# Will this change to a Trainium2 kernel pass its check?

The kernel runs 3 model parts in a row (tinystar, lstm, stablelm) on the 8 cores of one Trainium2 chip. It is written with Tile and Bass and kept as a source tree under src/, which a build step joins into one file. The check builds it, runs it in the instruction-level simulator with the race detector on, and compares the outputs with a reference. The source before the change passes.

## The change

~~~diff
--- a/src/duet.py
+++ b/src/duet.py
@@ -11,8 +11,12 @@
         self.own, self.vectors, self.ins = lanes.dma(), vectors, ins
     def turn(self, n):
         return lambda s: self.keys.turn(s, n)
-    def pump(self, n):
-        return lambda s: self.stream.pump(s, n)
+    def pump(self, n, behind=False):
+        def piece(s):
+            if behind:
+                s.sp.wait(s.dve, s.dve.n)
+            self.stream.pump(s, n)
+        return piece
     def drive(self, i, quarters, step=(0, 1)):
         return lambda s: cell.drive(s, self.arena, self.c, self.ls, i, quarters, step)
     def second_drive(self, s):
@@ -26,12 +30,16 @@
         return piece
     def own_inputs(self, s):
         project.own_columns(s, self.c, self.ls, s.dve)
-    def product(self, i):
-        return lambda s: project.product(s, self.arena, self.c, self.ls, i, 7)
-    def turned_rows(self, i):
-        return lambda s: project.turned(s, self.arena, self.c, self.ls, i, 7)
-    def first_rows(self, s):
-        project.first_rows(s, self.arena, self.c, self.ls, 6)
+    def own_rows(self, *steps):
+        def piece(s):
+            for n in steps:
+                project.rows(s, self.arena, self.c, self.ls, n, 7, s.act)
+        return piece
+    def first_rows(self, n):
+        def piece(s):
+            project.rows(s, self.arena, self.c, self.ls, n, 7, s.dve)
+            project.first_rows(s, self.arena, self.ls, n, 6)
+        return piece
     def statistics(self, s):
         heads.statistics(s, self.sl)
     def own_columns(self, s):
@@ -64,14 +72,14 @@
         low, high = (0, 1), (2, 3)
         return (
             (self.second_drive, self.pump(3), self.drive(1, low), self.turn(6)),
-            (self.drive(1, high), self.own_inputs, self.columns, self.pump(2), self.drive(2, low), self.turn(2), self.decode.prepare),
-            (self.product(0), self.drive(2, (2,)), self.first_rows, self.pump(2), self.drive(2, (3,)), self.turned_rows(0), self.turn(4)),
+            (self.drive(1, high), self.own_inputs, self.columns, self.pump(2), self.first_rows(0), self.drive(2, low), self.turn(2), self.decode.prepare),
+            (self.first_rows(1), self.pump(2, behind=True), self.drive(2, high), self.turn(4)),
             (self.statistics, self.drive(3, low + high)),
             (self.own_columns, self.pump(2), self.qkv(0), self.qkv(1), self.rotate),
-            (self.pump(4), self.queries, self.product(1), self.scores(0), self.turned_rows(1), self.rows(0)),
-            (self.pump(4), self.product(2), self.scores(1), self.scores(2), self.rows(1), self.weigh(0), self.weigh(1), self.rows(2), self.spread(0), self.spread(1)),
+            (self.pump(4), self.queries, self.own_rows(2, 3), self.scores(0), self.rows(0)),
+            (self.pump(4), self.own_rows(4, 5), self.scores(1), self.scores(2), self.rows(1), self.weigh(0), self.weigh(1), self.rows(2), self.spread(0), self.spread(1)),
             (self.scores(3), self.rows(3), self.weigh(2), self.weigh(3), self.qkv(2), self.mixed(0), self.mixed(1), self.spread(2),
-             self.taken(0), self.finished(0), self.spread(3), self.mixed(2), self.mixed(3)),
+             self.taken(0), self.finished(0), self.spread(3), self.own_rows(6), self.mixed(2), self.mixed(3)),
         )
     def sends(self):
         ls, sl, out = self.ls, self.sl, self.outputs
@@ -97,13 +105,10 @@
         with Section(lanes, "mix") as s:
             self.taken(1)(s)
             self.finished(1)(s)
-            self.turned_rows(2)(s)
-            self.product(3)(s)
+            self.own_rows(7)(s)
         for half in range(2):
             self.exchange.gather(sl.mixall[half][:].rearrange("p r u b -> p r (u b)"), sl.mixt[half][:].rearrange("p u b -> p (u b)"))
         output.run(lanes, arena, sl, 0)
-        with Section(lanes, "rows") as s:
-            self.turned_rows(3)(s)
         output.run(lanes, arena, sl, 1)
         rows = [outputs.rows(ls, i) for i in (2, 3)]
         last = [(sl.y2all[half][part], sl.y2[half][part], lambda r, half=half, part=part: sl.y2all[half][part, r, :], range(8))
--- a/src/lstm/load.py
+++ b/src/lstm/load.py
@@ -9,11 +9,12 @@
     return view[:, bass.ds(pid, 1)]
 def loads(ins, c, p):
     bias = ins["lstm_b_in"].rearrange("(o g c u) -> o g c u", o=1, g=4, c=8)
-    b_in = Load(p.b_in, *((p.b_in[0:1, q * P:(q + 1) * P], bias[:, q, bass.ds(c.pid, 1), :].rearrange("o c u -> o (c u)")) for q in range(4)))
+    b_row = own(c.pid, ins["lstm_b_o"].rearrange("(o c n) -> o c n", o=1, c=8)).rearrange("o c n -> o (c n)")
+    b_in = Load(p.b_in, *((p.b_in[0:1, q * P:(q + 1) * P], bias[:, q, bass.ds(c.pid, 1), :].rearrange("o c u -> o (c u)")) for q in range(4)),
+                (p.b_in[0:1, 4 * P:], b_row))
     c0 = own(c.pid, ins["lstm_c0"].rearrange("b (c u) -> b c u", c=8)).rearrange("b c u -> b (c u)")
-    b_row = own(c.pid, ins["lstm_b_o"].rearrange("(o c n) -> o c n", o=1, c=8)).rearrange("o c n -> o (c n)")
     w_own = own(c.pid, ins["lstm_w_o"].rearrange("(k p) (c u) -> p c k u", p=P, c=8)).rearrange("p c k u -> p (c k) u")
     h0 = [Load(t, (t[:], ins["lstm_h0"][:, i * HID // 2:(i + 1) * HID // 2])) for i, t in enumerate(p.h0)]
     return [gate_columns(c.pid, p.w_back, ins["lstm_w_back"]), gate_columns(c.pid, p.w_in, ins["lstm_w_in"]), *h0, Load(p.c0, (p.c0[:], c0)),
-            Load(p.b_row, (p.b_row[:], b_row)), b_in, Load(p.w_own, (p.w_own[:], w_own))]
+            b_in, Load(p.w_own, (p.w_own[:], w_own))]
 
--- a/src/lstm/plan.py
+++ b/src/lstm/plan.py
@@ -18,13 +18,12 @@
         self.gate = act.take("ls_gate", [P, 4, SEQS], F32)
         self.prod = act.take("ls_prod", [P, 2, SEQS], F32)
         self.xsend = act.take("ls_xsend", [P, STEPS, FT, PER], BF16)
-        self.yt = act.take("ls_yt", [P, 2, SEQS], BF16)
         self.y1 = [act.take(f"ls_y1{i}", [SEQS, 2, P], BF16) for i in range(4)]
         self.y0 = arena.region("act", skip=46080).take("y0", [P, FT * P], BF16)
         const = arena.region("const", skip=11 * 1024)
         self.w_own = const.take("ls_w_own", [P, KT, P], BF16)
-        self.b_in = const.take("ls_b_in", [P, 4 * P], BF16)
-        self.b_own = const.take("ls_b_own", [P, 1], F32)
+        self.b_in = const.take("ls_b_in", [P, 5 * P], BF16)
+        self.natural = const.take("ls_natural", [SEQS, SEQS], BF16)
         raw = arena.region("raw")
         self.w_in = raw.take("ls_w_in", [P, KT, 4 * P], BF16)
         self.w_back = raw.take("ls_w_back", [P, KT, 4 * P], BF16)
@@ -32,6 +31,5 @@
         self.h0 = [keys.take(f"ls_h0{i}", [SEQS, HID // 2], BF16) for i in range(2)]
         late = arena.region("ring", skip=62 * 1024)
         self.c0 = late.take("ls_c0", [SEQS, P], BF16)
-        self.b_row = late.take("ls_b_row", [1, P], BF16)
         self.first = late.take("ls_first", [P, P], BF16)
 
--- a/src/lstm/project.py
+++ b/src/lstm/project.py
@@ -1,44 +1,38 @@
 import concourse.bass as bass
 from src.common import moves
-from src.common.types import P, Act
+from src.common.types import P
 from src.lstm.config import AHEAD, FT, KT, PER, SEQS
+FIRST = (slice(0, SEQS), slice(SEQS, P))
 def own_columns(s, c, p, lane):
+    copy = s.lanes.nc.scalar.copy if lane is s.act else s.lanes.nc.vector.tensor_copy
     for i, n in enumerate(AHEAD):
         src = p.xt[i][:].rearrange("p r (n f b) -> p n f r b", f=FT, b=PER)[:, :, bass.ds(c.pid % FT, 1)]
         out = p.xown[:, i:i + n, :].rearrange("p n (f r b) -> p n f r b", f=1, r=8)
-        lane.mark((s.lanes.nc.scalar.copy if lane is s.act else s.lanes.nc.vector.tensor_copy)(out, src))
-    s.done(lane, p.xown, *p.xt)
-def product(s, arena, c, p, i, bank):
-    nc = s.lanes.nc
-    ps = arena.bank(bank)[:, 0:2 * SEQS]
+        lane.mark(copy(out, src))
+    lane.mark(copy(p.natural[:].rearrange("p (b r) -> p r b", r=8), c.ident[0:SEQS, 0:SEQS].rearrange("p (r b) -> p r b", r=8)))
+    s.done(lane, p.xown, p.natural, c.ident, *p.xt)
+def rows(s, arena, c, p, n, bank, lane):
+    nc, i, t = s.lanes.nc, *divmod(n, 2)
+    ps = arena.bank(bank)[0:SEQS, 0:P]
     s.claim(s.pe, bank)
     for k in range(KT):
-        nc.tensor.matmul(ps, lhsT=p.w_own[:, k, :], rhs=p.state[i][:, :, k, :], start=k == 0, stop=False)
-    last = nc.tensor.matmul(ps, lhsT=c.ident[:], rhs=p.xown[:, 2 * i:2 * i + 2, :], start=False, stop=True)
-    s.act.wait(s.pe, s.pe.mark(last))
-    s.claim(s.act, "yt read")
-    for t in range(2):
-        out, src = p.yt[:, t, :].rearrange("p (b r) -> p r b", r=8), ps[:, t * SEQS:(t + 1) * SEQS].rearrange("p (r b) -> p r b", r=8)
-        last = nc.scalar.activation(out, src, Act.Identity, bias=p.b_own[:, 0:1])
-    n = s.act.mark(last)
-    s.give(bank, s.act)
-    s.give("yt", s.act, n)
-    s.done(s.pe, p.w_own, p.state[i], p.xown, c.ident, arena.pairs[bank // 2])
-    s.done(s.act, p.yt, p.b_own, arena.pairs[bank // 2])
-def turned(s, arena, c, p, i, bank):
-    ps = arena.bank16(bank)[0:SEQS, 0:2 * P]
-    s.claim(s.pe, bank, "yt")
-    n = moves.turn(s, c, ps, [p.yt[:, t, :] for t in range(2)])
-    s.give("yt read", s.pe, n)
-    s.give(bank, s.act, moves.copy_after(s, s.act, p.y1[i][:].rearrange("p t u -> p (t u)"), ps, (s.pe, n)))
-    s.done(s.pe, p.yt, c.ident, arena.pairs[bank // 2])
-    s.hand(s.act, p.y1[i])
-    s.done(s.act, arena.pairs[bank // 2])
-def first_rows(s, arena, c, p, bank):
-    ps = arena.bank16(bank)[:, 0:P]
-    s.claim(s.pe, bank, "yt")
-    n = moves.turn(s, c, ps, [p.yt[:].rearrange("p t b -> p (t b)")[:, 0:P]])
-    s.give(bank, s.dve, moves.copy_after(s, s.dve, p.first[:], ps, (s.pe, n)))
-    s.done(s.pe, p.yt)
+        nc.tensor.matmul(ps, lhsT=p.state[i][:, t, k, :], rhs=p.w_own[:, k, :], start=k == 0, stop=False)
+    nc.tensor.matmul(ps, lhsT=p.xown[:, n, :], rhs=c.ident[:], start=False, stop=False)
+    k = s.pe.mark(nc.tensor.matmul(ps, lhsT=c.ones[:, 0:SEQS], rhs=p.b_in[:, 4 * P:], start=False, stop=True))
+    s.done(s.pe, p.w_own, p.state[i], p.xown, p.b_in, c.ident, c.ones, arena.pairs[bank // 2])
+    k = moves.copy_after(s, lane, p.y1[i][:, t, :], ps, (s.pe, k))
+    s.give(bank, lane, k)
+    s.give(("rows", n), lane, k)
+    s.hand(lane, p.y1[i])
+    s.done(lane, arena.pairs[bank // 2])
+def first_rows(s, arena, p, n, bank):
+    nc, part = s.lanes.nc, FIRST[n]
+    ps = arena.bank(bank)[part, 0:P]
+    s.claim(s.pe, bank, ("rows", n))
+    n = s.pe.mark(nc.tensor.matmul(ps, lhsT=p.natural[:, 0:part.stop - part.start], rhs=p.y1[0][:, n, :], start=True, stop=True))
+    s.give(bank, s.dve, moves.copy_after(s, s.dve, p.first[part, :], ps, (s.pe, n)))
+    s.hand(s.pe, p.y1[0])
+    s.done(s.pe, p.natural, arena.pairs[bank // 2])
     s.hand(s.dve, p.first)
+    s.done(s.dve, arena.pairs[bank // 2])
 
--- a/src/lstm/start.py
+++ b/src/lstm/start.py
@@ -29,12 +29,10 @@
     moves.copy_after(s, s.dve, by_core(p.h0t[:]), natural(ps[:, 0:KT * SEQS]), (s.pe, n))
     s.hand(s.dve, p.h0t)
     ps = arena.bank16(5)
-    nc.tensor.transpose(ps[:, 0:SEQS], p.c0[:], c.ident[0:SEQS, 0:SEQS])
-    n = s.pe.mark(nc.tensor.transpose(ps[:, SEQS:SEQS + 1], p.b_row[:], c.ident[0:1, 0:1]))
+    n = s.pe.mark(nc.tensor.transpose(ps[:, 0:SEQS], p.c0[:], c.ident[0:SEQS, 0:SEQS]))
     moves.copy_after(s, s.act, by_core(p.cell[0][:].unsqueeze(1)), natural(ps[:, 0:SEQS]), (s.pe, n))
-    moves.copy(s, s.act, p.b_own[:], ps[:, SEQS:SEQS + 1])
     cell.fold(s, p)
-    s.done(s.pe, *p.h0, p.c0, p.b_row, c.ident, arena.pairs[2])
+    s.done(s.pe, *p.h0, p.c0, c.ident, arena.pairs[2])
     s.done(s.dve, arena.pairs[2])
-    s.done(s.act, p.cell[0], p.b_own, arena.pairs[2])
+    s.done(s.act, p.cell[0], arena.pairs[2])
 
--- a/src/outputs.py
+++ b/src/outputs.py
@@ -5,21 +5,21 @@
     def __init__(self, nc, outs, pid):
         self.nc, self.outs, self.pid = nc, outs, pid
         self.y0 = nc.dram_tensor("y0all", [P, 8, D], BF16)
-        self.y1 = [nc.dram_tensor(f"y1all{i}", [SEQS, 8, 2 * P], BF16) for i in range(STEPS // 2)]
+        self.y1 = [nc.dram_tensor(f"y1all{i}", [SEQS, 2, 8 * P], BF16) for i in range(STEPS // 2)]
     def buffers(self):
         return [self.y0[:, :, :], *(t[:, :, :] for t in self.y1)]
     def tokens(self, ls, *cores):
         return self.y0[:, cores[0]:cores[-1] + 1, :], ls.y0[:], lambda r: self.y0[:, r, :], cores
     def rows(self, ls, i):
-        return self.y1[i][:, :, :], ls.y1[i][:].rearrange("b t u -> b (t u)"), lambda r: self.y1[i][:, r, :], range(8)
+        return self.y1[i][:, :, :], ls.y1[i][:], lambda r: self.y1[i][:, :, r * P:(r + 1) * P], range(8)
     def store_tokens(self):
         self.nc.sync.dma_start(out=self.outs[0].rearrange("(i c) d -> i c d", c=8), in_=self.y0[:, :, :], max_dma_last_dim=512,
                                cond=self.pid < 1)
     def store_rows(self, i):
-        for k in range(2):
-            first = (2 * i + k) * SEQS
-            rows = self.outs[1][first:first + SEQS, :].rearrange("b (r u) -> b r u", u=P)
-            self.nc.sync.dma_start(out=rows, in_=self.y1[i][:, :, k * P:(k + 1) * P], cond=self.pid < 1)
+        for t in range(2):
+            first = (2 * i + t) * SEQS
+            rows = self.outs[1][first:first + SEQS, :].rearrange("(b r) n -> r b n", r=8)
+            self.nc.sync.dma_start(out=rows, in_=self.y1[i][:, t, :].rearrange("(r b) n -> r b n", r=8), cond=self.pid < 1)
     def store_last(self, y2, half):
         rows = slice(half * 64, half * 64 + 64)
         self.nc.sync.dma_start(out=self.outs[2][rows, :], in_=y2[rows].rearrange("b r n -> b (r n)"), cond=self.pid < 1)
--- a/src/schedule.py
+++ b/src/schedule.py
@@ -28,11 +28,11 @@
     for i, slot in ((0, 5), (2, 2), (4, 3), (6, 4)):
         for load in values[i:i + 2]:
             load.over(slots[slot])
-    w_back, w_in, h0a, h0b, c0, b_row, b_in, w_own = lstm_load.loads(ins, c, ls)
+    w_back, w_in, h0a, h0b, c0, b_in, w_own = lstm_load.loads(ins, c, ls)
     for slot, loads in ((0, w_q), (1, w_k), (6, (c0, *w_v))):
         for load in loads:
             load.over(slots[slot])
-    return [*first, *second[:3], w_back, w_in, h0a, h0b, b_in, w_own, *second[3:], c0, b_row, *values[:2], *keys[:12], *w_q, *keys[12:15], *w_v, *w_k,
+    return [*first, *second[:3], w_back, w_in, h0a, h0b, b_in, w_own, *second[3:], c0, *values[:2], *keys[:12], *w_q, *keys[12:15], *w_v, *w_k,
             keys[15], *values[2:12], *w_o, *values[12:]]
 def run(tc, ins, outs):
     nc = tc.nc
--- a/src/tinystar/layers.py
+++ b/src/tinystar/layers.py
@@ -3,7 +3,7 @@
 def run(lanes, arena, c, p, stream, exchange, ins, vectors, y, tail, keys):
     gap = start.run(lanes, arena, c, p, stream, ins, *vectors)
     for l in range(LAYERS):
-        project.run(lanes, arena, c, p, l, stream, ((5, 0), (2, 4))[l])
+        project.run(lanes, arena, c, p, l, stream, ((5, 0), (2, 3))[l])
         exchange.gather(p.kvall[l][:], p.kv[:])
         if l == 0:
             start.later(lanes, arena, c, p, gap)
~~~

## Review

The first question is which files src/ holds, so that the memory plan, the lanes and the sections can be located.

~~~text
$ wc -l src/*
    1 src/NAME
  206 src/build.py
   38 src/common/arena.py
   37 src/common/consts.py
   45 src/common/exchange.py
   15 src/common/moves.py
   28 src/common/norm.py
   76 src/common/order.py
   45 src/common/stream.py
    6 src/common/types.py
    7 src/common/warm.py
  115 src/duet.py
   58 src/lstm/cell.py
    6 src/lstm/config.py
   18 src/lstm/load.py
   36 src/lstm/plan.py
   43 src/lstm/project.py
   39 src/lstm/start.py
   31 src/lstm/steps.py
   10 src/main.py
   25 src/outputs.py
   52 src/schedule.py
  143 src/stablelm/attend.py
   11 src/stablelm/config.py
   91 src/stablelm/heads.py
   17 src/stablelm/keys.py
   42 src/stablelm/load.py
   16 src/stablelm/output.py
   55 src/stablelm/plan.py
  174 src/tinystar/attend.py
   16 src/tinystar/config.py
  122 src/tinystar/ffn.py
   17 src/tinystar/layers.py
   53 src/tinystar/load.py
   47 src/tinystar/plan.py
   84 src/tinystar/project.py
   60 src/tinystar/start.py
 1885 total
~~~

The listing gave 37 files, among them src/common/order.py with 76 lines. How do claim, give, done, hand, mark and wait work in src/common/order.py?

~~~text
$ cat -n src/common/order.py | sed -n '1,76p'
1	class Lane:
2	    def __init__(self, engine, sem):
3	        self.engine, self.sem, self.n, self.seen = engine, sem, 0, {}
4	    def mark(self, inst, by=1):
5	        inst.then_inc(self.sem, by)
6	        self.n += by
7	        return self.n
8	    def wait(self, other, n):
9	        if n > self.seen.get(other, 0):
10	            self.engine.wait_ge(other.sem, n)
11	            self.seen[other] = n
12	    def wait_self(self):
13	        self.wait(self, self.n)
14	class Lanes:
15	    def __init__(self, tc, dmas):
16	        nc = tc.nc
17	        self.tc, self.nc = tc, nc
18	        self.spare = [tc.alloc_semaphore(f"dma{i}") for i in range(dmas)]
19	        self.pe = Lane(nc.tensor, tc.alloc_semaphore("lane_pe"))
20	        self.act = Lane(nc.scalar, tc.alloc_semaphore("lane_act"))
21	        self.dve = Lane(nc.vector, tc.alloc_semaphore("lane_dve"))
22	        self.pool = Lane(nc.gpsimd, tc.alloc_semaphore("lane_pool"))
23	        self.sp = Lane(nc.sync, None)
24	        self.dmas = []
25	    def dma(self):
26	        lane = Lane(None, self.spare.pop(0))
27	        self.dmas.append(lane)
28	        return lane
29	class Section:
30	    def __init__(self, lanes, name):
31	        self.lanes, self.name, self.keys, self.credits, self.arrivals = lanes, name, {}, {}, {}
32	        self.ends, self.hands, self.banks = {}, [], {}
33	        self.pe, self.act, self.dve, self.pool, self.sp = lanes.pe, lanes.act, lanes.dve, lanes.pool, lanes.sp
34	    def _all(self):
35	        return [self.pe, self.act, self.dve, self.pool, self.sp, *self.lanes.dmas]
36	    def __enter__(self):
37	        for lane in self._all():
38	            lane.n, lane.seen = 0, {}
39	        self.guard = self.lanes.tc.tile_critical(name=self.name, done=self.keys)
40	        self.guard.__enter__()
41	        return self
42	    def done(self, lane, *tensors):
43	        self.banks.update({(lane, t.name): (lane.n, t) for t in tensors if t.name.startswith("banks")})
44	        self.ends.setdefault(lane, {}).update((t.name, t) for t in tensors if not t.name.startswith("banks"))
45	    def hand(self, lane, *tensors, skip=0):
46	        self.hands.append((lane, lane.n + skip, tensors))
47	    def alone(self, c, lane, *tensors):
48	        self.hand(lane, *tensors)
49	        lane.mark(lane.engine.copy(c.spark[:], c.minus_half[:]) if lane is self.act else lane.engine.engine_nop())
50	    def early(self, lane, *tensors):
51	        lane.engine.clobber_nop([lane.engine.lower_ap(t[:]) for t in tensors])
52	    def give(self, what, lane, n=None):
53	        self.credits.setdefault(what, []).append((lane, lane.n if n is None else n))
54	    def claim(self, lane, *what):
55	        for one in what:
56	            for other, n in self.credits.pop(one, ()):
57	                lane.wait(other, n)
58	    def arrived(self, lane, tensor):
59	        for dma, n in self.arrivals.get(tensor.name, ()):
60	            lane.wait(dma, n)
61	    def load(self, lane, out, in_, *tensors, engine=None, run=None):
62	        cap = {"max_dma_last_dim": run} if run else {}
63	        n = lane.mark((engine or self.lanes.nc.sync).dma_start(out=out, in_=in_, **cap), 16)
64	        if tensors:
65	            self.done(lane, *tensors)
66	        return n
67	    def __exit__(self, *args):
68	        if args[0] is None:
69	            for (lane, _), (n, bank) in self.banks.items():
70	                self.keys.setdefault((lane.sem, n), []).append(bank[:])
71	            for lane, n, tensors in self.hands:
72	                self.keys.setdefault((lane.sem, min(n, lane.n)), []).extend(t[:] for t in tensors)
73	            for lane in self._all():
74	                if lane.n:
75	                    self.keys.setdefault((lane.sem, lane.n), []).extend(t[:] for t in self.ends.get(lane, {}).values())
76	        return self.guard.__exit__(*args)
~~~

In src/common/order.py each Lane wait compares one semaphore count, a Section resets all counts, and done/hand turn into (semaphore, count) keys given to tile_critical. The listing gave src/duet.py with 115 lines. What is the full order of pieces in the duet before the change?

~~~text
$ cat -n src/duet.py | sed -n '1,80p'
1	from src.common import norm
2	from src.common.order import Section
3	from src.common.types import Act
4	from src.common.warm import warm
5	from src.lstm import cell, project, start, steps
6	from src.stablelm import attend, heads, load, output
7	class Duet:
8	    def __init__(self, lanes, arena, c, ls, sl, keys, stream, exchange, ins, vectors):
9	        self.lanes, self.arena, self.c, self.ls, self.sl, self.stream, self.exchange = lanes, arena, c, ls, sl, stream, exchange
10	        self.keys, self.decode = keys, attend.Decode(lanes.nc, arena, c, sl)
11	        self.own, self.vectors, self.ins = lanes.dma(), vectors, ins
12	    def turn(self, n):
13	        return lambda s: self.keys.turn(s, n)
14	    def pump(self, n):
15	        return lambda s: self.stream.pump(s, n)
16	    def drive(self, i, quarters, step=(0, 1)):
17	        return lambda s: cell.drive(s, self.arena, self.c, self.ls, i, quarters, step)
18	    def second_drive(self, s):
19	        self.drive(0, range(4), (1,))(s)
20	    def columns(self, s):
21	        load.columns(s, self.arena, self.c, self.sl, 4)
22	    def warm(self, n):
23	        def piece(s):
24	            warm(s, self.arena, 5, self.c.ident[:], self.ls.w_back[:, 0, :], n)
25	            s.done(s.pe, self.c.ident)
26	        return piece
27	    def own_inputs(self, s):
28	        project.own_columns(s, self.c, self.ls, s.dve)
29	    def product(self, i):
30	        return lambda s: project.product(s, self.arena, self.c, self.ls, i, 7)
31	    def turned_rows(self, i):
32	        return lambda s: project.turned(s, self.arena, self.c, self.ls, i, 7)
33	    def first_rows(self, s):
34	        project.first_rows(s, self.arena, self.c, self.ls, 6)
35	    def statistics(self, s):
36	        heads.statistics(s, self.sl)
37	    def own_columns(self, s):
38	        load.own_input(s, self.c, self.sl, self.own)
39	    def qkv(self, part):
40	        return lambda s: heads.project(s, self.arena, self.c, self.sl, part)
41	    def rotate(self, s):
42	        heads.rotate(s, self.sl)
43	    def queries(self, s):
44	        heads.spread(s, self.arena, self.c, self.sl, self.decode)
45	    def scores(self, g):
46	        return lambda s: self.decode.scores(s, g)
47	    def rows(self, *groups):
48	        return lambda s: self.decode.rows(s, *groups)
49	    def weigh(self, g):
50	        return lambda s: self.decode.weigh(s, g)
51	    def spread(self, g):
52	        return lambda s: self.decode.spread(s, g)
53	    def mixed(self, g):
54	        return lambda s: self.decode.mix(s, g)
55	    def taken(self, half):
56	        def piece(s):
57	            self.decode.take(s, 2 * half)
58	            self.decode.take(s, 2 * half + 1)
59	            self.decode.new_weights(s, half)
60	        return piece
61	    def finished(self, half):
62	        return lambda s: self.decode.finish(s, half)
63	    def pieces(self):
64	        low, high = (0, 1), (2, 3)
65	        return (
66	            (self.second_drive, self.pump(3), self.drive(1, low), self.turn(6)),
67	            (self.drive(1, high), self.own_inputs, self.columns, self.pump(2), self.drive(2, low), self.turn(2), self.decode.prepare),
68	            (self.product(0), self.drive(2, (2,)), self.first_rows, self.pump(2), self.drive(2, (3,)), self.turned_rows(0), self.turn(4)),
69	            (self.statistics, self.drive(3, low + high)),
70	            (self.own_columns, self.pump(2), self.qkv(0), self.qkv(1), self.rotate),
71	            (self.pump(4), self.queries, self.product(1), self.scores(0), self.turned_rows(1), self.rows(0)),
72	            (self.pump(4), self.product(2), self.scores(1), self.scores(2), self.rows(1), self.weigh(0), self.weigh(1), self.rows(2), self.spread(0), self.spread(1)),
73	            (self.scores(3), self.rows(3), self.weigh(2), self.weigh(3), self.qkv(2), self.mixed(0), self.mixed(1), self.spread(2),
74	             self.taken(0), self.finished(0), self.spread(3), self.mixed(2), self.mixed(3)),
75	        )
76	    def sends(self):
77	        ls, sl, out = self.ls, self.sl, self.outputs
78	        first = lambda cores, *rows: [lambda: self.exchange.to_first(*(out.rows(ls, i) for i in rows), kept=[out.tokens(ls, *cores)])]
79	        steps = [first((0, 1)), first((2, 3)), [lambda: self.exchange.gather(sl.x[:], ls.first[:])], first((4,)), first((5,), 0), first((6,)),
80	                 first((7,), 1) + [lambda: out.store_rows(0)]]
~~~

src/duet.py showed the pieces up to line 80. How do lines 80 to 115 open the sections and call the sends?

~~~text
$ cat -n src/duet.py | sed -n '80,115p'
80	                 first((7,), 1) + [lambda: out.store_rows(0)]]
81	        return steps + [[out.store_tokens, lambda: out.store_rows(1)]]
82	    def run(self, outputs):
83	        self.outputs = outputs
84	        lanes, arena, c, ls, sl = self.lanes, self.arena, self.c, self.ls, self.sl
85	        start.send_inputs(ls, self.exchange)
86	        with Section(lanes, "start_state") as s:
87	            start.start_state(s, arena, c, ls)
88	            c.table(s, Act.Exp)
89	            load.small(s, self.ins, sl, self.vectors)
90	            self.keys.turn(s, 6)
91	        for n, (pieces, sends) in enumerate(zip(self.pieces(), self.sends())):
92	            steps.run(lanes, arena, c, ls, n, self.exchange, pieces, sends)
93	            if n == 3:
94	                norm.power(lanes, c, sl, self.exchange.cc.last_trigger)
95	                with Section(lanes, "centre") as s:
96	                    heads.turned(s, arena, c, sl)
97	        with Section(lanes, "mix") as s:
98	            self.taken(1)(s)
99	            self.finished(1)(s)
100	            self.turned_rows(2)(s)
101	            self.product(3)(s)
102	        for half in range(2):
103	            self.exchange.gather(sl.mixall[half][:].rearrange("p r u b -> p r (u b)"), sl.mixt[half][:].rearrange("p u b -> p (u b)"))
104	        output.run(lanes, arena, sl, 0)
105	        with Section(lanes, "rows") as s:
106	            self.turned_rows(3)(s)
107	        output.run(lanes, arena, sl, 1)
108	        rows = [outputs.rows(ls, i) for i in (2, 3)]
109	        last = [(sl.y2all[half][part], sl.y2[half][part], lambda r, half=half, part=part: sl.y2all[half][part, r, :], range(8))
110	                for half, part in enumerate((slice(0, 64), slice(64, 128)))]
111	        self.exchange.to_first(rows[0], last[0], rows[1], last[1], settle=ls.y0[:])
112	        for i in (2, 3):
113	            outputs.store_rows(i)
114	        for half in range(2):
115	            outputs.store_last(sl.y2all[half], half)
~~~

Those lines of src/duet.py opened one section per step through steps.run, then the sections mix and rows, with y1 tiles 2 and 3 sent at line 111. How does src/lstm/steps.py order pieces, gathers and sends within a step?

~~~text
$ cat -n src/lstm/steps.py | sed -n '1,31p'
1	from src.common.order import Section
2	from src.common.warm import warm
3	from src.lstm import cell
4	def run(lanes, arena, c, p, n, exchange, pieces, after):
5	    i, t = divmod(n, 2)
6	    with Section(lanes, f"step{n}") as s:
7	        s.early(s.pe, arena.pairs[i % 2])
8	        s.early(s.act, p.gate, p.prod, arena.pairs[i % 2])
9	        s.early(s.dve, p.gate, p.prod, *p.cell, p.send[t])
10	        if n == 0:
11	            for q in cell.ORDER:
12	                cell.back(s, arena, p, 0, 0, q, p.h0t)
13	            warm(s, arena, 4, c.ident[:], p.w_back[:, 0, :], 8)
14	            s.done(s.pe, c.ident)
15	            def add(q):
16	                cell.drive(s, arena, c, p, 0, (q,), (0,))
17	                return s.pe.n
18	            state = p.h0t
19	        else:
20	            state = p.state[(n - 1) // 2]
21	            add = lambda q: s.pe.mark(cell.back(s, arena, p, i, t, q, state[:, (n - 1) % 2]))
22	        cell.advance(s, arena, p, i, t, add)
23	        s.give(p.w_back.name, s.pe)
24	        s.done(s.pe, p.w_back, arena.pairs[i % 2])
25	        s.hand(s.pe, state)
26	        s.sp.wait(s.dve, s.dve.n)
27	        for piece in pieces:
28	            piece(s)
29	    exchange.gather(p.state[i][:, t], p.send[t][:])
30	    for piece in after:
31	        piece()
~~~

src/lstm/steps.py runs advance, then sp.wait on dve, then the pieces, then the gather of p.state outside the section. Where does src/lstm/plan.py place b_in, w_own, y1, y0, first and state?

~~~text
$ cat -n src/lstm/plan.py | sed -n '1,36p'
1	from src.common.types import BF16, F32, P
2	from src.lstm.config import AHEAD, FT, HID, KT, PER, SEQS, STEPS
3	class Plan:
4	    def inputs(self, n, k):
5	        src = self.xt[0] if n == 0 else self.xt[1]
6	        return src[:].rearrange("p r (n f b) -> p n f r b", f=FT, b=PER)[:, max(n - 1, 0), k]
7	    def __init__(self, arena):
8	        early = arena.region("act", skip=3072)
9	        self.xt = [early.take(f"ls_xt{i}", [P, 8, n * FT * PER], BF16) for i, n in enumerate(AHEAD)]
10	        act = arena.region("act", skip=12 * 1024)
11	        self.state = [act.take(f"ls_state{i}", [P, 2, KT, SEQS], BF16) for i in range(4)]
12	        h0t = act.at
13	        self.h0t = act.take("ls_h0t", [P, KT, SEQS], BF16)
14	        self.xown = arena.place("ls_xown", [P, STEPS, SEQS], BF16, h0t)
15	        act = arena.region("act", skip=36 * 1024)
16	        self.send = [act.take(f"ls_send{i}", [P, SEQS], BF16) for i in range(2)]
17	        self.cell = [act.take(f"ls_cell{i}", [P, SEQS], F32) for i in range(2)]
18	        self.gate = act.take("ls_gate", [P, 4, SEQS], F32)
19	        self.prod = act.take("ls_prod", [P, 2, SEQS], F32)
20	        self.xsend = act.take("ls_xsend", [P, STEPS, FT, PER], BF16)
21	        self.yt = act.take("ls_yt", [P, 2, SEQS], BF16)
22	        self.y1 = [act.take(f"ls_y1{i}", [SEQS, 2, P], BF16) for i in range(4)]
23	        self.y0 = arena.region("act", skip=46080).take("y0", [P, FT * P], BF16)
24	        const = arena.region("const", skip=11 * 1024)
25	        self.w_own = const.take("ls_w_own", [P, KT, P], BF16)
26	        self.b_in = const.take("ls_b_in", [P, 4 * P], BF16)
27	        self.b_own = const.take("ls_b_own", [P, 1], F32)
28	        raw = arena.region("raw")
29	        self.w_in = raw.take("ls_w_in", [P, KT, 4 * P], BF16)
30	        self.w_back = raw.take("ls_w_back", [P, KT, 4 * P], BF16)
31	        keys = arena.region("keys", skip=60 * 1024 + P)
32	        self.h0 = [keys.take(f"ls_h0{i}", [SEQS, HID // 2], BF16) for i in range(2)]
33	        late = arena.region("ring", skip=62 * 1024)
34	        self.c0 = late.take("ls_c0", [SEQS, P], BF16)
35	        self.b_row = late.take("ls_b_row", [1, P], BF16)
36	        self.first = late.take("ls_first", [P, P], BF16)
~~~

In const, from skip 11264 on, src/lstm/plan.py places w_own, b_in and b_own; the change puts natural behind the larger b_in. How large are SEQS, HID, KT, PER, FT, STEPS and AHEAD in src/lstm/config.py?

~~~text
$ cat -n src/lstm/config.py | sed -n '1,6p'
1	STEPS, SEQS, HID = 8, 96, 1024
2	KT = HID // 128
3	FT = 6
4	FIRST_I, PER = 32, 12
5	IN, FORGET, CELL, OUT = range(4)
6	AHEAD = (1, STEPS - 1)
~~~

src/lstm/config.py gave SEQS 96, HID 1024, FT 6, PER 12, STEPS 8, so KT is 8 and FIRST in the change is rows 0:96 and 96:128. Hazards to settle: the larger b_in and natural against their neighbours. What does src/stablelm/plan.py place in the region const?

~~~text
$ cat -n src/stablelm/plan.py | sed -n '1,55p'
1	from src.common.types import BF16, F32, P
2	from src.stablelm.config import BATCH, CHUNK, GROUPS, HALF, HEADS, KT, OWN, PER, ROT, RUN
3	KB = 1024
4	VALUES = (("ring", 45 * KB), ("ring", 18 * KB), ("ring", 27 * KB), ("ring", 36 * KB), ("raw", 0), ("ring", 0), ("keys", 0), ("keys", 8 * KB))
5	class Plan:
6	    def __init__(self, arena):
7	        const = arena.region("const", skip=14 * KB + 512)
8	        self.rows = const.take("sl_rows", [2 * KT, P], BF16)
9	        self.vec = const.take("sl_vec", [P, 2 * KT], F32)
10	        self.bias = const.take("sl_bias", [P, 3 * OWN], BF16)
11	        self.cs16 = const.take("sl_cs16", [P, 4, ROT], BF16)
12	        self.cs = const.take("sl_cs", [P, 4, ROT], F32)
13	        self.stack = const.take("sl_stack", [P, OWN // HEADS], BF16)
14	        self.place = const.take("sl_place", [P, PER], F32)
15	        self.quarter = const.take("sl_quarter", [P, GROUPS], F32)
16	        self.w = [arena.region("ring", skip=skip * KB).take(f"sl_w{n}", [P, KT, OWN], BF16) for n, skip in (("q", 0), ("k", 9), ("v", 54))]
17	        self.w_o = arena.region("ring", skip=9 * KB).take("sl_w_o", [P, KT, OWN], BF16)
18	        keys = arena.region("keys")
19	        self.keys = [keys.take(f"sl_k{i}", [P, CHUNK, P, 2], BF16) for i in range(BATCH // CHUNK)]
20	        keys = arena.region("keys", skip=P)
21	        self.raw = [keys.take(f"sl_raw{i}", [P, CHUNK, RUN], BF16) for i in range(BATCH // CHUNK)]
22	        places = [(name, skip + at) for name, skip in VALUES for at in (0, 4 * KB)]
23	        self.values = [arena.region(name, skip=skip).take(f"sl_v{i}", [P, CHUNK, RUN], BF16) for i, (name, skip) in enumerate(places)]
24	        early = arena.region("act")
25	        self.x = early.take("sl_x", [P, 8, P], BF16)
26	        self.xown = early.take("sl_xown", [P, OWN], BF16)
27	        self.st = early.take("sl_st", [P, 2, 6], F32)
28	        self.mv = early.take("sl_mv", [P, 2], F32)
29	        self.rstd = early.take("sl_rstd", [P, 1], F32)
30	        self.stat = early.take("sl_stat", [P, 8, GROUPS], F32)
31	        self.ht = arena.region("act", skip=26112).take("sl_ht", [P, KT, P], BF16)
32	        early = arena.region("act", skip=26112 + 4 * KB)
33	        self.qkv = early.take("sl_qkv", [P, 3 * OWN], F32)
34	        self.rot = early.take("sl_rot", [P, 2, 8 * 2 * ROT], F32)
35	        self.qd = early.take("sl_qd", [P, OWN], BF16)
36	        self.qx = early.take("sl_qx", [P, 2, HEADS, BATCH], BF16)
37	        assert early.at <= arena.region("act", skip=36 * KB).at
38	        late = arena.region("act", skip=8 * KB)
39	        self.y2all = [late.take(f"sl_y2all{i}", [P, 8, OWN], BF16) for i in range(2)]
40	        self.xn = arena.region("act", skip=43904).take("sl_xn", [P, HALF], BF16)
41	        dead = arena.region("const", skip=2 * KB)
42	        self.scores = dead.take("sl_scores", [P, GROUPS, P], F32)
43	        self.back = dead.take("sl_back", [P, GROUPS, P], BF16)
44	        self.weights = dead.take("sl_weights", [P, GROUPS, P], BF16)
45	        self.px = [dead.take(f"sl_px{g}", [P, 2, 8, PER], BF16) for g in range(GROUPS)]
46	        self.conv = dead.take("sl_conv", [P, 2, P], F32)
47	        assert dead.at <= arena.region("const", skip=11 * KB).at
48	        late = arena.region("act", skip=16 * KB)
49	        self.m1 = late.take("sl_m1", [P, HEADS, P], BF16)
50	        self.mix32 = late.take("sl_mix32", [P, OWN], F32)
51	        self.mixb = late.take("sl_mixb", [P, OWN], BF16)
52	        self.mixt = [late.take(f"sl_mixt{i}", [P, 2, P // 2], BF16) for i in range(2)]
53	        self.y2 = [late.take(f"sl_y2{i}", [P, OWN], BF16) for i in range(2)]
54	        late = arena.region("act", skip=3 * KB)
55	        self.mixall = [late.take(f"sl_mixall{i}", [P, 8, 2, P // 2], BF16) for i in range(2)]
~~~

src/stablelm/plan.py places sl_rows and the tiles behind it in const from 14848 on, and its tiles from 2 KB on end by 11 KB. The change's w_own, b_in and natural run from 11264 to 11264 + 2048 + 1280 + 192 = 14784, so no overlap there. Which banks, pairs and tiles does src/lstm/cell.py touch in drive, back and advance?

~~~text
$ cat -n src/lstm/cell.py | sed -n '1,58p'
1	from src.common.types import P, Act, Alu
2	from src.lstm.config import CELL, FORGET, FT, IN, KT, OUT, SEQS
3	ORDER = (FORGET, IN, CELL, OUT)
4	def gate(arena, i, t, q):
5	    bank = t if q in (FORGET, CELL) else 1 - t
6	    return arena.bank(2 * (i % 2) + bank)[:, q * SEQS:(q + 1) * SEQS]
7	def fold(s, p):
8	    both = p.w_in[:, 0:2, :]
9	    s.dve.mark(s.lanes.nc.vector.tensor_tensor(both, both, p.w_in[:, FT:KT, :], Alu.add))
10	    s.hand(s.dve, p.w_in)
11	def drive(s, arena, c, p, i, quarters, steps=(0, 1)):
12	    nc = s.lanes.nc
13	    s.claim(s.pe, ("gates", i % 2))
14	    for q in quarters:
15	        for t in steps:
16	            out = gate(arena, i, t, q)
17	            for k in range(FT):
18	                nc.tensor.matmul(out, lhsT=p.w_in[:, k, q * P:(q + 1) * P], rhs=p.inputs(2 * i + t, k), start=i > 0 and q == IN and k == 0, stop=False,
19	                                 skip_group_check=True)
20	            last = nc.tensor.matmul(out, lhsT=p.b_in[:, q * P:(q + 1) * P], rhs=c.ones[:, 0:SEQS], start=False, stop=False, skip_group_check=True)
21	    s.pe.mark(last)
22	    s.done(s.pe, p.w_in, p.b_in, *(p.xt[min(2 * i + t, 1)] for t in steps), c.ones, arena.pairs[i % 2])
23	def back(s, arena, p, i, t, q, state):
24	    for k in range(KT):
25	        last = s.lanes.nc.tensor.matmul(gate(arena, i, t, q), lhsT=p.w_back[:, k, q * P:(q + 1) * P], rhs=state[:, k, :],
26	                                        start=i + t == 0 and q in (FORGET, IN) and k == 0, stop=k == KT - 1, skip_group_check=True)
27	    return last
28	def advance(s, arena, p, i, t, add):
29	    nc = s.lanes.nc
30	    old, new = p.cell[t], p.cell[1 - t]
31	    over = {CELL: FORGET, OUT: IN}
32	    read = {}
33	    for q in ORDER:
34	        if q in over:
35	            s.pe.wait(s.act, read[over[q]])
36	        s.act.wait(s.pe, add(q))
37	        read[q] = s.act.mark(nc.scalar.activation(p.gate[:, q, :], gate(arena, i, t, q), Act.Tanh, scale=1.0 if q == CELL else 0.5))
38	        if q == FORGET:
39	            s.dve.wait(s.act, read[q])
40	            s.dve.mark(nc.vector.scalar_tensor_tensor(p.prod[:, 1, :], p.gate[:, q, :], 1.0, old[:], Alu.add, Alu.mult))
41	        if q == CELL:
42	            s.dve.wait(s.act, read[q])
43	            s.dve.mark(nc.vector.scalar_tensor_tensor(p.prod[:, 0, :], p.gate[:, IN, :], 1.0, p.gate[:, q, :], Alu.add, Alu.mult))
44	            s.dve.wait_self()
45	            summed = s.dve.mark(nc.vector.tensor_tensor(p.prod[:, 1, :], p.prod[:, 0, :], p.prod[:, 1, :], Alu.add))
46	    s.give(("gates", i % 2), s.act)
47	    s.done(s.act, arena.pairs[i % 2])
48	    s.act.wait(s.dve, summed)
49	    n = s.act.mark(nc.scalar.activation(p.prod[:, 0, :], p.prod[:, 1, :], Act.Tanh, scale=0.5))
50	    s.dve.wait(s.act, read[OUT])
51	    s.dve.mark(nc.vector.tensor_scalar(p.gate[:, OUT, :], p.gate[:, OUT, :], 0.5, 0.5, Alu.mult, Alu.add))
52	    s.dve.wait_self()
53	    s.dve.mark(nc.vector.tensor_scalar(new[:], p.prod[:, 1, :], 0.5, None, Alu.mult))
54	    s.dve.wait(s.act, n)
55	    s.hand(s.act, p.gate, p.prod)
56	    s.dve.mark(nc.vector.tensor_tensor(p.send[t][:], p.gate[:, OUT, :], p.prod[:, 0, :], Alu.mult))
57	    s.hand(s.dve, p.send[t])
58	    s.hand(s.dve, p.gate, p.prod, *p.cell, skip=1)
~~~

Drive and advance use pairs 0 and 1. New hazard: rows(0) in step 1 reads p.xown on PE in the section in which DVE writes it. What does columns in src/stablelm/load.py do between own_inputs and first_rows(0), and does PE there wait for a DVE count taken after own_inputs?

~~~text
$ cat -n src/stablelm/load.py | sed -n '1,42p'
1	import concourse.bass as bass
2	from src.common.stream import Load, split
3	from src.common.types import P, Alu
4	from src.stablelm.config import CHUNK, E, GROUPS, KT, OWN, PER
5	def small(s, ins, p, lane):
6	    act = s.lanes.nc.scalar
7	    for n, name in enumerate(("stablelm_g_a", "stablelm_b_a")):
8	        s.load(lane, p.rows[n * KT:(n + 1) * KT, :], ins[name].rearrange("(r p) -> r p", p=P), engine=act)
9	    for n, name in enumerate(("stablelm_b_q", "stablelm_b_k", "stablelm_b_v")):
10	        s.load(lane, p.bias[0:1, n * OWN:(n + 1) * OWN], ins[name].rearrange("(o n) -> o n", o=1), engine=act)
11	    for n, name in enumerate(("stablelm_cos", "stablelm_cos", "stablelm_sin", "stablelm_sin")):
12	        s.load(lane, p.cs16[:, n, :], ins[name][0:1, :].partition_broadcast(P).rearrange("p o n -> p (o n)"), engine=act)
13	    s.done(lane, p.rows, p.bias, p.cs16)
14	def columns(s, arena, c, p, bank):
15	    nc, n = s.lanes.nc, 2 * KT
16	    ps = arena.bank16(bank)[:, 0:n]
17	    k = s.pe.mark(nc.tensor.transpose(ps, p.rows[:], c.ident[0:n, 0:n]))
18	    s.dve.mark(nc.vector.tensor_copy(p.cs[:], p.cs16[:]))
19	    for h in range(2):
20	        rows = slice(h * E, (h + 1) * E)
21	        s.dve.mark(nc.vector.tensor_copy(p.stack[rows, :], c.ident[rows, rows]))
22	    s.dve.mark(nc.vector.memset(p.quarter[:], 0.0))
23	    s.dve.wait_self()
24	    s.dve.mark(nc.vector.tensor_scalar(p.cs[:, 2, :], p.cs[:, 2, :], -1.0, None, Alu.mult))
25	    for g in range(GROUPS):
26	        rows = slice(g * PER, (g + 1) * PER)
27	        s.dve.mark(nc.vector.tensor_copy(p.place[rows, :], c.ident[rows, rows]))
28	        s.dve.mark(nc.vector.memset(p.quarter[rows, g:g + 1], 1.0))
29	    s.dve.wait(s.pe, k)
30	    s.dve.mark(nc.vector.tensor_copy(p.vec[:], ps))
31	    s.done(s.pe, p.rows, arena.pairs[bank // 2])
32	    s.done(s.dve, p.vec, p.cs, p.cs16, p.stack, p.place, p.quarter, c.ident, arena.pairs[bank // 2])
33	def cache(tensors, src, copies):
34	    view = lambda b: src[b:b + CHUNK].rearrange("b h (hi lo) e -> (h hi) b (lo e)", lo=4)
35	    return [Load(t, *copies(t[:], view(CHUNK * i))) for i, t in enumerate(tensors)]
36	def weights(ins, p):
37	    view = lambda name, ks: ins["stablelm_w_" + name].rearrange("(k p) n -> p k n", p=P)[:, ks]
38	    halves = (slice(0, KT // 2), slice(KT // 2, KT))
39	    return [[Load(t, *split(t[:, ks], view(name, ks), 4)) for ks in halves] for t, name in zip((*p.w, p.w_o), "qkvo")]
40	def own_input(s, c, p, lane):
41	    src = p.x[:].rearrange("b (q r) n -> b q (r n)", r=2)[:, bass.ds(c.pid % 4, 1), :]
42	    s.load(lane, p.xown[:], src.rearrange("b q n -> b (q n)"), p.xown, p.x)
~~~

Columns puts no wait on PE; own_inputs marks DVE, and rows(0) claims only bank 7, which drive, advance and columns do not give. Does Tile itself order instructions of different engines inside a tile_critical section, as docs/ tells it?

~~~text
$ grep -rnE 'tile_critical|race detector|race_detect|happens.before' docs
(library or docs, not printed)
~~~

docs/trainium-docs/programming-models/02-tile.md line 118 says that Tile puts no wait between two instructions of the same critical section's body. src/common/exchange.py and the PSUM partition rule for output rows 96:128 were not opened. Does the check report the unordered accesses of ls_xown?

## Verdict

1. The change moves the projection of step 0 into section step1, behind own_inputs, columns and pump(2). Before, product(0) read xown in section step2 (src/duet.py 67-68), a later section than that of the DVE copies, whose own_columns lists xown with done.
2. Now rows(0) on PE reads xown in the section where DVE writes it. Its claim of bank 7 finds no credit: columns (src/stablelm/load.py 14-32), drive and advance (src/lstm/cell.py) give none for it. The PE waits of advance (cell.py 35) are on ACT counts taken before own_inputs. Columns makes DVE wait for PE, not the reverse. Tile puts no wait between instructions of one tile_critical body (02-tile.md 118). PE and DVE are unordered on ls_xown: this should fire.
3. natural is covered: first_rows claims ("rows", n), a DVE count behind the natural copy.
4. Const memory: natural ends at 11264 + 2048 + 1280 + 192 = 14784, below sl_rows at 14848.
5. Open, weighed lower: the exchange's views of y1 and the matmul output at partition 96. Row order b*8+r in natural and in store_rows agrees on the lines of the change.

Forecast: data race.

## The check

~~~text
tile_stack_tinystar_lstm_stablelm.py: 35 modules, 1711 lines
E   concourse.bass_interp.WorkerRaceCondition: Worker process crashed during simulation: 1 (exit code 1), 2 (exit code 1), 3 (exit code 1), 4 (exit code 1), 5 (exit code 1), 6 (exit code 1), 7 (exit code 1), 8 (exit code 1)
E   Worker 1 raised bass_rust.RaceCondition: Single-core race (core 0)
E   READ(timed_kernel/ls_xown_151) without proper synchronization with prior op WRITE(timed_kernel/ls_xown_151) which is DVE instruction #172, but this READ is only synchronized with DVE instructions through #160.
E   Prior Instruction I-3136 : DVE TensorCopy wait:S[DMAHOSTGEN3_88]>=32 out=[dt.bfloat16@timed_kernel/ls_xown_151_set:[[768, 128], [1, 96]]] in=[dt.bfloat16@timed_kernel/ls_xt0_144_set:R[DVE_tmp_10492][[576, 128], [72, 8], [1, 12]]]  update:S[lane_dve]++1 layer=timed_kernel
E   Current Instruction I-3168 :  PE Matmult out=[dt.float32@banks67_set+512:[[1024, 96], [1, 128]]] in=[dt.bfloat16@timed_kernel/ident_264_set:[[128, 128], [1, 128]], dt.bfloat16@timed_kernel/ls_xown_151_set:[[768, 128], [1, 96]]] start_tensor_calc=False stop_tensor_calc=False tile_size=(128, 128) tile_position=(0, 0)  layer=timed_kernel
E   Prior WRITE AP: PhysicalAccessPattern(ap=[[768, 128], [1, 96]], offset=0, dtype=dt.bfloat16, dynamic_ap_info=None, memref='timed_kernel/ls_xown_151', memsetref='timed_kernel/ls_xown_151_set', shape_register=None, bass_ap=None)
E   Current READ AP: PhysicalAccessPattern(ap=[[768, 128], [1, 96]], offset=0, dtype=dt.bfloat16, dynamic_ap_info=None, memref='timed_kernel/ls_xown_151', memsetref='timed_kernel/ls_xown_151_set', shape_register=None, bass_ap=None)
E   Shadow view of prior WRITE:955
E   Shadow view of current READ:955
E   Prior Instruction Traceback:
E     File "test_sim_stack_tinystar_lstm_stablelm.py", line 1161, in test_tile_stack_tinystar_lstm_stablelm
E       _rtest()
E     File "test_sim_stack_tinystar_lstm_stablelm.py", line 867, in test_tile_stack_tinystar_lstm_stablelm
E       _ret = tile_stack_tinystar_lstm_stablelm_kernel(tc, ins, outs)
E     File "src/main.py:10, in tile_stack_tinystar_lstm_stablelm_kernel
E       schedule__run(tc, ins, outs)
E     File "src/schedule.py:52, in schedule__run
E       duet__Duet(lanes, arena, c, ls, sl, keys, stream, exchange, ins, vectors[0]).run(outputs)
E     File "src/duet.py:100, in run
E       lstm_steps__run(lanes, arena, c, ls, n, self.exchange, pieces, sends)
E     File "src/lstm/steps.py:28, in lstm_steps__run
E       piece(s)
E     File "src/duet.py:32, in own_inputs
E       lstm_project__own_columns(s, self.c, self.ls, s.dve)
E     File "src/lstm/project.py:11, in lstm_project__own_columns
E       lane.mark(copy(out, src))
E   Current Instruction Traceback:
E     File "test_sim_stack_tinystar_lstm_stablelm.py", line 1161, in test_tile_stack_tinystar_lstm_stablelm
E       _rtest()
E     File "test_sim_stack_tinystar_lstm_stablelm.py", line 867, in test_tile_stack_tinystar_lstm_stablelm
E       _ret = tile_stack_tinystar_lstm_stablelm_kernel(tc, ins, outs)
E     File "src/main.py:10, in tile_stack_tinystar_lstm_stablelm_kernel
E       schedule__run(tc, ins, outs)
E     File "src/schedule.py:52, in schedule__run
E       duet__Duet(lanes, arena, c, ls, sl, keys, stream, exchange, ins, vectors[0]).run(outputs)
E     File "src/duet.py:100, in run
E       lstm_steps__run(lanes, arena, c, ls, n, self.exchange, pieces, sends)
E     File "src/lstm/steps.py:28, in lstm_steps__run
E       piece(s)
E     File "src/duet.py:40, in piece
...
E     File "src/lstm/project.py:20, in lstm_project__rows
E       nc.tensor.matmul(ps, lhsT=p.xown[:, n, :], rhs=c.ident[:], start=False, stop=False)
E   caused by RuntimeError: in instruction I-3168: OpDebugInfo(OpDebugInfoData { op_name: None, tensorizer_id: None, filename: Some("tile_stack_tinystar_lstm_stablelm.py"), lineno: Some(395), bass_funcname: Some("lstm_project__rows"), kernel_name: Some("test_tile_stack_tinystar_lstm_stablelm:timed_kernel"), 
E   (The other workers' errors are in this exception's `raised`, and on stderr.)
1 failed
~~~

## Finding the cause

The race detector confirmed the unordered pair on ls_xown: DVE copy I-3136 from src/lstm/project.py line 11 against PE matmul I-3168 from line 20. Does a credit given after the xown copies and claimed by rows order the pair, and does the rest of the check then pass?

The message names a PE read of ls_xown (I-3168, src/lstm/project.py line 20, in rows) against the DVE write I-3136 (line 11, in own_columns). The write is DVE instruction #172, while PE is synchronized with DVE only through #160. Both now lie in section step1: own_inputs is followed by columns, pump(2) and the new piece first_rows(0), which calls rows. rows claims only bank 7, for which no credit exists in step1, and Tile puts no wait between instructions of one critical section's body. Before the change product(0) stood in section step2, a later section than that of the copies, whose own_columns lists xown with done. The line of the change that set it off is the step 1 entry of pieces in src/duet.py, which places self.first_rows(0) behind self.own_inputs without a DVE credit for PE.

~~~diff
--- a/src/lstm/project.py
+++ b/src/lstm/project.py
@@ -9,12 +9,13 @@
         src = p.xt[i][:].rearrange("p r (n f b) -> p n f r b", f=FT, b=PER)[:, :, bass.ds(c.pid % FT, 1)]
         out = p.xown[:, i:i + n, :].rearrange("p n (f r b) -> p n f r b", f=1, r=8)
         lane.mark(copy(out, src))
+    s.give("xown", lane)
     lane.mark(copy(p.natural[:].rearrange("p (b r) -> p r b", r=8), c.ident[0:SEQS, 0:SEQS].rearrange("p (r b) -> p r b", r=8)))
     s.done(lane, p.xown, p.natural, c.ident, *p.xt)
 def rows(s, arena, c, p, n, bank, lane):
     nc, i, t = s.lanes.nc, *divmod(n, 2)
     ps = arena.bank(bank)[0:SEQS, 0:P]
-    s.claim(s.pe, bank)
+    s.claim(s.pe, bank, "xown")
     for k in range(KT):
         nc.tensor.matmul(ps, lhsT=p.state[i][:, t, k, :], rhs=p.w_own[:, k, :], start=k == 0, stop=False)
     nc.tensor.matmul(ps, lhsT=p.xown[:, n, :], rhs=c.ident[:], start=False, stop=False)
~~~

PE waits in step1 for the DVE count of the second xown copy, so the race on ls_xown should be gone. In later sections the claim finds no credit and adds nothing. The check likely passes; the output rows 96:128 in PSUM and the y1 views were not verified and remain the main risk.

~~~text
tile_stack_tinystar_lstm_stablelm.py: 35 modules, 1712 lines
Relative error of output 0 in the simulator: 4.566e-03
Relative error of output 1 in the simulator: 4.888e-03
Relative error of output 2 in the simulator: 5.971e-03
1 passed
~~~

The fix was run again with one part left out at a time (lines of the changed kernel):
- src/lstm/project.py:12: needed; without it: E   concourse.bass_interp.WorkerRaceCondition: Worker process crashed during simulation: 1 (exit code 1), 2 (exit code 1), 3 (exit code 1), 4 (exit code 1), 5 (exit code 1), 6 (exit code 1), 7 (exit c
- src/lstm/project.py:17: needed; without it: E   concourse.bass_interp.WorkerRaceCondition: Worker process crashed during simulation: 1 (exit code 1), 2 (exit code 1), 3 (exit code 1), 4 (exit code 1), 5 (exit code 1), 6 (exit code 1), 7 (exit c

## Why

The change calls rows for step 0 through first_rows(0) in section step1, behind own_inputs. There own_columns in src/lstm/project.py writes ls_xown on DVE, and the PE matmul at line 20 reads it, with no PE wait that covers the copy. The check raised RaceCondition: the write was DVE instruction #172, while the read was synchronized with DVE only through #160. With a credit "xown" given after the copies and claimed on PE in rows before the matmuls, the check passed; with either line left out, it ended in WorkerRaceCondition again.

In these runs the PE read of ls_xown failed in the section of the DVE copy when no PE wait covered that copy, and held in later sections or, in that same section, behind a claimed DVE count.

Read before the verdict: src/common/order.py:1-76, src/duet.py:1-80, src/duet.py:80-115, src/lstm/steps.py:1-31, src/lstm/plan.py:1-36, src/lstm/config.py:1-6, src/stablelm/plan.py:1-55, src/lstm/cell.py:1-58, src/stablelm/load.py:1-42.
